# Will this change to a Trainium2 kernel pass its check?

The kernel runs 3 model parts in a row (gptneo, yuan, nllbd) on the 8 cores of one Trainium2 chip. It is written with Tile and Bass and kept as a source tree under src/, which a build step joins into one file. The check builds it, runs it in the instruction-level simulator with the race detector on, and compares the outputs with a reference. The source before the change passes.

## The change

~~~diff
--- a/src/common/arena.py
+++ b/src/common/arena.py
@@ -36,7 +36,8 @@
     )),
     (E, 8192, (*((f"turn{i}", [128, 256], F32) for i in (1, 2, 3, 4)),)),
     (E, 8192, (
-        ("p0", [128, 128, 8], BF16), ("p1", [128, 128, 8], BF16), ("pd0", [128, 8, 128], BF16), ("pd1", [128, 8, 128], BF16),
+        ("p0", [128, 128], F32), ("p1", [128, 128], F32), ("pn", [128, 256], BF16), ("pt", [128, 256], BF16),
+        ("pd", [128, 8, 256], BF16),
     )),
     (E, 8192, (("y1_all", [128, 8, 256], BF16),)),
     (E + 8192, 16384, (("spread", [128, 8, 1024], BF16),)),
@@ -53,8 +54,7 @@
         ("w_o", [128, 16, 256], BF16), ("cos", [128, 128], F32), ("sin", [128, 64], F32),
         ("ms", [128, 1], F32), ("rs", [128, 1], F32), ("q16", [128, 256], BF16), ("v16", [128, 256], BF16),
         ("s_new", [128, 2], F32), ("p_new", [128, 2], F32), ("shift", [128, 2], F32), ("sum", [128, 2], F32), ("tot", [128, 2], F32),
-        ("of8", [128, 8], F32), ("mask", [128, 128], F32), ("inv0", [128, 128], BF16), ("inv1", [128, 128], BF16),
-        ("diag0", [128, 128], BF16), ("diag1", [128, 128], BF16),
+        ("own8", [128, 8], F32), ("rsq", [128, 1], F32), ("diag0", [128, 128], BF16), ("diag1", [128, 128], BF16),
         ("mixt", [128, 256], BF16), ("mixes", [128, 8, 256], BF16), ("y1", [128, 256], BF16),
         ("gb3f", [128, 6, 8], F32), ("own3", [7, 128], BF16), ("wide3", [2, 1024], BF16), ("up3", [4, 128], BF16),
     )),
--- a/src/common/consts.py
+++ b/src/common/consts.py
@@ -11,18 +11,15 @@
     k.pool.memset(at["mhalf"][:, :], -0.5).then_inc(boot, 1)
     k.pool.memset(at["ones"][:, :], 1.0).then_inc(boot, 1)
     k.pool.wait_ge(boot, 4)
-    k.pool.tensor_copy(at["perm"][:, :].rearrange("p (j g i) -> p j g i", j=4, i=2), at["ident"][:, :].rearrange("p (g j i) -> p j g i", j=4, i=2)).then_inc(boot, 1)
-    k.pool.tensor_copy(at["unperm"][:, :].rearrange("p (g j i) -> p g j i", j=4, i=2), at["ident"][:, :].rearrange("p (j g i) -> p g j i", j=4, i=2)).then_inc(boot, 1)
+    k.pool.tensor_copy(at["perm"][:, :].rearrange("p (f g) -> p f g", f=4), at["ident"][:, :].rearrange("p (g f) -> p f g", f=4)).then_inc(boot, 1)
+    k.pool.tensor_copy(at["unperm"][:, :].rearrange("p (g f) -> p g f", f=4), at["ident"][:, :].rearrange("p (f g) -> p g f", f=4)).then_inc(boot, 1)
 def later(k):
-    at, mask = k.at, k.sem["mask"]
+    at = k.at
     k.dve.memset(at["spread"][:, :, :], 0.0).then_inc(k.sem["spread"], 1)
     k.dve.wait_ge(k.sem["boot"], BOOT)
     k.dve.tensor_reduce(
-        at["of8"][:, :], at["ident"][:, :].rearrange("q (p f) -> q f p", f=8), axis=k.x_axis, op=OP.add
-    ).then_inc(mask, 1)
-    k.dve.wait_ge(mask, 1)
-    of8 = at["of8"][:, :].rearrange("p (j i) -> p j i", i=2).unsqueeze(2).broadcast_to([128, 4, 16, 2])
-    k.dve.tensor_copy(at["mask"][:, :].rearrange("p (j g i) -> p j g i", j=4, i=2), of8).then_inc(mask, 1)
+        at["own8"][:, :], at["ident"][:, :].rearrange("q (c p) -> q c p", c=8), axis=k.x_axis, op=OP.add
+    ).then_inc(k.sem["mask"], 1)
 def causal(k, neg):
     mask = k.at["causal"]
     k.pool.memset(mask[:, :], 0.0).then_inc(k.sem["causal"], 1)
--- a/src/common/names.py
+++ b/src/common/names.py
@@ -9,7 +9,7 @@
     "sum_pe", "sum_act", "sum_dve",
     "got_parts", "got_y0t", "got_y0",
     "kt_pe", "kt_act", "kt_dve", "rms", "qkv_pe", "qkv_act", "rot_dve", "qt_pe", "spread",
-    "sc_pe", "pt_pe", "soft_dve0", "soft_act0", "soft_dve1", "soft_act1", "pv_pe", "mix_act", "w_o", "o_pe", "o_act",
+    "sc_pe", "soft_dve", "soft_act", "pv_pe", "mix_act", "w_o", "o_pe", "o_act",
     "got_mix", "got_y1",
     "small3", "pick", "causal", "mem_pe", "mem_act", "mem_dve", "ln", "ln_pe", "ln_act", "ln_dve", "proj_pe", "proj_act", "proj_dve",
     "at_pe", "at_dve", "at_act", "mix3", "merge_pe", "merge", "mlp_pe", "mlp_act", "mlp_dve", "own3", "fin_pe", "fin_dve",
--- a/src/nllbd/memory.py
+++ b/src/nllbd/memory.py
@@ -6,15 +6,14 @@
     for i in range(config.MEM_LOADS, config.MEM_LOADS + 5):
         k.pe.wait_ge(sem[f"ring{i % RING}"], LOAD * (i // RING + 1))
     k.pe.wait_ge(sem["pick"], 1)
-    k.pe.wait_ge(sem["soft_act0"], 2)
-    k.pe.wait_ge(sem["soft_act1"], 2)
-    k.pe.wait_ge(sem["soft_dve0"], 8)
+    k.pe.wait_ge(sem["kt_act"], 16)
+    k.pe.wait_ge(sem["kt_dve"], 16)
     for a in range(3):
         if a == 2:
             k.pe.wait_ge(sem["mem_act"], 1)
-        pe.transposes(k, a % 2, [at["mem"][:, a, t::8] for t in range(8)]).then_inc(sem["mem_pe"], 1)
+        pe.transposes(k, 4 + a % 2, [at["mem"][:, a, t::8] for t in range(8)]).then_inc(sem["mem_pe"], 1)
         out = at["memt"][:, :, a * 128 : a * 128 + 128]
-        tile = k.bank16(a % 2).rearrange("p (t n) -> p t n", t=8)
+        tile = k.bank16(4 + a % 2).rearrange("p (t n) -> p t n", t=8)
         if a % 2:
             k.dve.wait_ge(sem["mem_pe"], a + 1)
             k.dve.tensor_copy(out, tile).then_inc(sem["mem_dve"], 1)
@@ -24,7 +23,7 @@
     k.pe.wait_ge(sem["mem_act"], 2)
     k.pe.wait_ge(sem["mem_dve"], 1)
     everything = slice(0, 128)
-    keys = k.bank[4][:, 0:384]
+    keys = k.bank[6][:, 0:384]
     pe.chain(k, keys, [(at["w_ck"][:, t, :], at["memt"][:, t, :]) for t in range(8)], stop=False, skip_group_check=True)
     for a in range(3):
         row = bias.along_partitions(k, at["own3"], 4, everything)
@@ -33,10 +32,10 @@
     for a in range(3):
         pairs = [(at["memt"][:, t, a * 128 : a * 128 + 128], at["w_cv"][:, t, :]) for t in range(8)]
         pairs.append(bias.along_columns(k, at["own3"], 5, everything))
-        mm = pe.chain(k, k.bank[5][:, a * 128 : a * 128 + 128], pairs)
+        mm = pe.chain(k, k.bank[7][:, a * 128 : a * 128 + 128], pairs)
     mm.then_inc(sem["mem_pe"], 1)
     k.act.wait_ge(sem["mem_pe"], 4)
     k.act.activation(at["kct"][:, :], keys, ACT.Copy).then_inc(sem["mem_act"], 1)
     k.dve.wait_ge(sem["mem_pe"], 5)
-    k.dve.tensor_copy(at["vc"][:, :], k.bank[5][:, 0:384]).then_inc(sem["mem_dve"], 1)
+    k.dve.tensor_copy(at["vc"][:, :], k.bank[7][:, 0:384]).then_inc(sem["mem_dve"], 1)
 
--- a/src/schedule.py
+++ b/src/schedule.py
@@ -10,9 +10,8 @@
 from src.yuan import load as yuan_load
 def store(k):
     flat = [k.at[f"y{i}_all"][:, :, :].rearrange("p a c -> p (a c)") for i in range(3)]
-    rows = k.outs[0][:, :].rearrange("(g j i) c -> j g i c", j=4, i=2)
-    for j in range(4):
-        k.act.dma_start(rows[j, :, :, :], flat[0][32 * j : 32 * j + 32, :])
+    for f in range(4):
+        k.act.dma_start(k.outs[0][f::4, :], flat[0][32 * f : 32 * f + 32, :])
     k.sp.dma_start(k.outs[2][:, :], flat[2])
     k.sp.dma_start(k.outs[1][:, :], flat[1])
 def gptneo_layer(k):
@@ -42,12 +41,9 @@
             keys.emit(k, n)
         if n >= 2:
             scores.emit(k, n - 2)
-        if n == 20:
-            soft.emit(k, 0)
-    soft.emit(k, 1)
+    soft.emit(k)
     memory.emit(k)
-    for h in range(2):
-        values.emit(k, h)
+    values.emit(k)
     output.emit(k)
 def nllbd_layer(k):
     at, sem = k.at, k.sem
--- a/src/yuan/keys.py
+++ b/src/yuan/keys.py
@@ -2,13 +2,14 @@
 from src.common.names import ACT, LOAD, RING
 from src.yuan import config
 def emit(k, n):
-    at, sem, i = k.at, k.sem, config.KEY_LOADS + n
+    at, sem, i, bank = k.at, k.sem, config.KEY_LOADS + n, 4 + n % 4
     k.pe.wait_ge(sem[f"ring{i % RING}"], LOAD * (i // RING + 1))
-    k.pe.wait_ge(sem["kt_dve" if n % 2 else "kt_act"], n // 2)
+    if n >= 4:
+        k.pe.wait_ge(sem["kt_dve" if n % 2 else "kt_act"], n // 2 - 1)
     tiles = [at["kv"][:, n, r * 128 : r * 128 + 128] for r in range(8)]
-    pe.transposes(k, 6 + n % 2, tiles).then_inc(sem["kt_pe"], 1)
-    out = at["kt"][:, n, :].rearrange("p (f r c) -> p f r c", f=8, r=8)
-    tile = k.bank16(6 + n % 2).rearrange("p (r c f) -> p f r c", f=8, r=8)
+    pe.transposes(k, bank, tiles).then_inc(sem["kt_pe"], 1)
+    out = at["kt"][:, n, :].rearrange("p (c r s) -> p c r s", c=8, r=8)
+    tile = k.bank16(bank).rearrange("p (r c s) -> p c r s", c=8, r=8)
     if n % 2:
         k.dve.wait_ge(sem["kt_pe"], n + 1)
         k.dve.tensor_copy(out, tile).then_inc(sem["kt_dve"], 1)
--- a/src/yuan/load.py
+++ b/src/yuan/load.py
@@ -1,6 +1,5 @@
-def block(past, n):
-    head = past[:, n // 16, :, :].rearrange("(g f) (p r) e -> g p f (r e)", f=8, r=8)
-    return head[n % 16, :, :, :]
+def blocks(past):
+    return past[:, :, :, :].rearrange("(g f) h (p r) e -> g (f h p) (r e)", f=4, r=8)
 def projections(k):
     out = []
     for c, n in enumerate("qkv"):
@@ -8,11 +7,11 @@
         out += [(k.at["w_qkv"][:, c, r : r + 2, :], src[:, r : r + 2, :], None) for r in (0, 2, 4, 6)]
     return out
 def keys(k):
-    past = k.ins["yuan_k_past"][:, :, :, :]
-    return [(k.at["kv"][:, n, :], block(past, n), None if n else ("got_y0t", 16)) for n in range(32)]
+    past = blocks(k.ins["yuan_k_past"])
+    return [(k.at["kv"][:, n, :], past[n, :, :], None if n else ("got_y0t", 16)) for n in range(32)]
 def values(k):
-    past = k.ins["yuan_v_past"][:, :, :, :]
-    return [(k.at["kv"][:, n, :], block(past, n), ("kt_pe", n + 1)) for n in range(32)]
+    past = blocks(k.ins["yuan_v_past"])
+    return [(k.at["kv"][:, n, :], past[n, :, :], ("kt_pe", n + 1)) for n in range(32)]
 def small(k):
     cos, sin = k.ins["yuan_cos"][0:1, :], k.ins["yuan_sin"][0:1, :]
     return [(k.at["turns"][:, 64 * i : 64 * i + 64], src) for i, src in enumerate((cos, cos, sin))]
--- a/src/yuan/output.py
+++ b/src/yuan/output.py
@@ -2,11 +2,11 @@
 from src.common.names import ACT
 def emit(k):
     at, sem = k.at, k.sem
-    k.pool.wait_ge(sem["mix_act"], 2)
+    k.pool.wait_ge(sem["mix_act"], 1)
     exchange.gather(k, at["mixes"][:, :, :], at["mixt"][:, :], "got_mix")
     k.pe.wait_ge(sem["w_o"], 16 * 4)
     k.pe.wait_ge(sem["qkv_act"], 1)
-    acc = k.bank[0][:, 0:256]
+    acc = k.bank[3][:, 0:256]
     k.pe.matmul(acc, at["unperm"][:, :], at["y0"][:, :], start=True, stop=False)
     k.pe.wait_ge(sem["got_mix"], exchange.ALL)
     for t in range(16):
--- a/src/yuan/project.py
+++ b/src/yuan/project.py
@@ -1,6 +1,7 @@
 from src.common import exchange
 from src.common.names import ACT, BF16, LOAD, OP, RING
 from src.yuan import config
+BANKS = 3, 0, 1
 def emit(k):
     at, sem = k.at, k.sem
     k.dve.wait_ge(sem["got_y0t"], exchange.ALL)
@@ -11,6 +12,8 @@
     ).then_inc(sem["rms"], 1)
     k.pool.wait_ge(sem["rms"], 2)
     k.pool.tensor_tensor(at["rs"][:, :], at["ms"][:, :], at["mhalf"][:, :], OP.pow).then_inc(sem["rms"], 1)
+    k.dve.wait_ge(sem["rms"], 3)
+    k.dve.tensor_scalar(at["rsq"][:, :], at["rs"][:, :], config.SCALE, None, op0=OP.mult).then_inc(sem["rms"], 1)
     k.pe.wait_ge(sem["got_y0t"], exchange.ALL)
     for t in range(16):
         xt = at["msgs0"][:, t // 2, t % 2 * 64 : t % 2 * 64 + 64].bitcast(BF16)
@@ -19,10 +22,10 @@
             if t % 4 == 0:
                 k.pe.wait_ge(sem[f"ring{i % RING}"], LOAD * (i // RING + 1))
             w = at["w_qkv"][:, c, t // 2, t % 2 * 256 : t % 2 * 256 + 256]
-            mm = k.pe.matmul(k.bank[3 + c][:, 0:256], xt, w, start=t == 0, stop=t == 15)
+            mm = k.pe.matmul(k.bank[BANKS[c]][:, 0:256], xt, w, start=t == 0, stop=t == 15)
             if t == 15:
                 mm.then_inc(sem["qkv_pe"], 1)
     k.act.wait_ge(sem["rms"], 3)
     k.act.wait_ge(sem["qkv_pe"], 3)
-    k.act.activation(at["v16"][:, :], k.bank[5][:, 0:256], ACT.Copy, scale=at["rs"][:, :]).then_inc(sem["qkv_act"], 1)
+    k.act.activation(at["v16"][:, :], k.bank[BANKS[2]][:, 0:256], ACT.Copy, scale=at["rs"][:, :]).then_inc(sem["qkv_act"], 1)
 
--- a/src/yuan/rotate.py
+++ b/src/yuan/rotate.py
@@ -1,11 +1,11 @@
 from src.common.names import OP
+from src.yuan.project import BANKS
 SPREAD, SCORE = 9, 13
-def products(k, bank, t1, t2):
+def products(k, bank, rs, t1, t2):
     at, d = k.at, k.sem["rot_dve"]
     x = bank[:, 0:256].rearrange("p (h t e) -> p h t e", h=2, t=2)
     cos = at["cos"][:, :].unsqueeze(1).broadcast_to([128, 2, 128])
     sin = at["sin"][:, :].unsqueeze(1).broadcast_to([128, 2, 64])
-    rs = at["rs"][:, 0:1]
     k.dve.scalar_tensor_tensor(t1, bank[:, 0:256].rearrange("p (h e) -> p h e", h=2), rs, cos, OP.mult, OP.mult).then_inc(d, 1)
     k.dve.scalar_tensor_tensor(t2[:, :, 0, :], x[:, :, 1, :], rs, sin, OP.mult, OP.mult).then_inc(d, 1)
     k.dve.scalar_tensor_tensor(t2[:, :, 1, :], x[:, :, 0, :], rs, sin, OP.mult, OP.mult).then_inc(d, 1)
@@ -17,9 +17,9 @@
     at, sem, d = k.at, k.sem, k.sem["rot_dve"]
     split = lambda name: at[name][:, :].rearrange("p (h t e) -> p h t e", h=2, t=2)
     k.dve.wait_ge(sem["vec_dve"], 3)
-    k.dve.wait_ge(sem["rms"], 3)
+    k.dve.wait_ge(sem["rms"], 4)
     k.dve.wait_ge(sem["qkv_pe"], 1)
-    products(k, k.bank[3], at["turn1"][:, :].rearrange("p (h e) -> p h e", h=2), split("turn2"))
+    products(k, k.bank[BANKS[0]], at["rsq"][:, 0:1], at["turn1"][:, :].rearrange("p (h e) -> p h e", h=2), split("turn2"))
     k.dve.wait_ge(d, 3)
     halves(k, split("q16"), split("turn1"), split("turn2"))
     k.pe.wait_ge(d, 5)
@@ -28,7 +28,7 @@
             k.bank16(2)[:, h * 128 : h * 128 + 128], at["q16"][:, h * 128 : h * 128 + 128], at["ident"][:, :]
         ).then_inc(sem["qt_pe"], 1)
     k.dve.wait_ge(sem["qkv_pe"], 2)
-    products(k, k.bank[4], at["turn3"][:, :].rearrange("p (h e) -> p h e", h=2), split("turn4"))
+    products(k, k.bank[BANKS[1]], at["rs"][:, 0:1], at["turn3"][:, :].rearrange("p (h e) -> p h e", h=2), split("turn4"))
     k.dve.wait_ge(sem["qt_pe"], 2)
     k.dve.wait_ge(sem["spread"], 1)
     k.dve.tensor_copy(at["spread"][:, :, 0::33], k.bank16(2)[:, 0:256].rearrange("p (w m) -> p w m", m=32)).then_inc(d, 1)
--- a/src/yuan/scores.py
+++ b/src/yuan/scores.py
@@ -1,17 +1,18 @@
 from src.yuan import rotate
 def emit(k, n):
-    at, sem, h, g = k.at, k.sem, n // 16, n % 16
+    at, sem = k.at, k.sem
     if n == 0:
         k.pe.wait_ge(sem["rot_dve"], rotate.SPREAD)
+        k.pe.wait_ge(sem["qkv_act"], 1)
     k.pe.wait_ge(sem["kt_dve" if n % 2 else "kt_act"], n // 2 + 1)
-    for m in (2 * g, 2 * g + 1):
-        for j in range(4):
-            f = 2 * j + m % 2
+    for h in range(2):
+        for f in range(4):
+            c = 2 * f + h
             mm = k.pe.matmul(
-                k.bank[h][32 * j : 32 * j + 32, 0:128],
-                at["spread"][:, 4 * h + j, m * 32 : m * 32 + 32], at["kt"][:, n, f * 128 : f * 128 + 128],
-                start=m == 0, stop=m == 31, tile_position=(0, 32 * j),
+                k.bank[h][32 * f : 32 * f + 32, 0:128],
+                at["spread"][:, 4 * h + f, n * 32 : n * 32 + 32], at["kt"][:, n, c * 128 : c * 128 + 128],
+                start=n == 0, stop=n == 31, tile_position=(0, 32 * f),
             )
-    if g == 15:
-        mm.then_inc(sem["sc_pe"], 1)
+        if n == 31:
+            mm.then_inc(sem["sc_pe"], 1)
 
--- a/src/yuan/soft.py
+++ b/src/yuan/soft.py
@@ -1,44 +1,39 @@
 from src.common import softmax
 from src.common.names import ACT, OP
-from src.yuan import config, rotate
-def emit(k, h):
-    at, sem, d, a = k.at, k.sem, k.sem[f"soft_dve{h}"], k.sem[f"soft_act{h}"]
-    new, shift, tot = at["s_new"][:, h : h + 1], at["shift"][:, h : h + 1], at["tot"][:, h : h + 1]
-    p8, scale = at[f"p{h}"], config.SCALE
-    scores = k.bank[h][:, 0:128]
-    k.dve.wait_ge(sem["sc_pe"], h + 1)
+from src.yuan import rotate
+EXPANDED, DIAGONAL = 17, 19
+def emit(k):
+    at, sem, d, a = k.at, k.sem, k.sem["soft_dve"], k.sem["soft_act"]
+    col = lambda name, h: at[name][:, h : h + 1]
+    scores = [k.bank[h][:, 0:128] for h in range(2)]
     k.dve.wait_ge(sem["rot_dve"], rotate.SCORE)
-    k.dve.reduce_max(shift, scores, axis=k.x_axis).then_inc(d, 1)
-    k.dve.wait_ge(d, 1)
-    k.dve.tensor_scalar(shift, shift, new, -scale, op0=OP.max, op1=OP.mult).then_inc(d, 1)
-    k.act.wait_ge(d, 2)
-    softmax.exp(k, p8[:, :, :], scores.unsqueeze(2).broadcast_to([128, 128, 8]), shift, scale, at["sum"][:, h : h + 1], a)
-    k.act.activation(at["p_new"][:, h : h + 1], new, ACT.Exp, bias=shift, scale=scale).then_inc(a, 1)
-    k.dve.wait_ge(a, 2)
-    k.dve.tensor_scalar(
-        tot, at["sum"][:, h : h + 1], 0.125, at["p_new"][:, h : h + 1], op0=OP.mult, op1=OP.add
-    ).then_inc(d, 1)
-    k.dve.wait_ge(d, 3)
-    k.dve.reciprocal(tot, tot).then_inc(d, 1)
-    k.dve.wait_ge(d, 4)
-    k.dve.tensor_scalar(at[f"inv{h}"][:, :], at["ident"][:, :], tot, None, op0=OP.mult).then_inc(d, 1)
-    k.dve.tensor_scalar(
-        at[f"diag{h}"][:, :], at["unperm"][:, :], at["p_new"][:, h : h + 1], tot,
-        op0=OP.mult, op1=OP.mult,
-    ).then_inc(d, 1)
-    k.pe.wait_ge(d, 5)
-    for r in range(8):
-        mm = k.pe.matmul(
-            k.bank[4 + 2 * h + r // 4][:, r % 4 * 128 : r % 4 * 128 + 128],
-            p8[:, r * 16 : r * 16 + 16, :].rearrange("p a b -> p (a b)"), at[f"inv{h}"][:, :],
-        )
-        if r % 4 == 3:
-            mm.then_inc(sem["pt_pe"], 1)
-    k.dve.wait_ge(sem["mask"], 2)
-    for half in range(2):
-        k.dve.wait_ge(sem["pt_pe"], 2 * h + half + 1)
-        k.dve.tensor_tensor(
-            at[f"pd{h}"][:, 4 * half : 4 * half + 4, :], k.bank[4 + 2 * h + half][:, :].rearrange("p (r c) -> p r c", r=4),
-            at["mask"][:, :].unsqueeze(1).broadcast_to([128, 4, 128]), OP.mult,
+    for h in range(2):
+        k.dve.wait_ge(sem["sc_pe"], h + 1)
+        k.dve.reduce_max(col("shift", h), scores[h], axis=k.x_axis).then_inc(d, 1)
+    for h in range(2):
+        k.dve.wait_ge(d, h + 1)
+        k.dve.tensor_scalar(col("shift", h), col("shift", h), col("s_new", h), -1.0, op0=OP.max, op1=OP.mult).then_inc(d, 1)
+    for h in range(2):
+        k.act.wait_ge(d, h + 3)
+        softmax.exp(k, at[f"p{h}"][:, :], scores[h], col("shift", h), 1.0, col("sum", h), a)
+        k.act.activation(col("p_new", h), col("s_new", h), ACT.Exp, bias=col("shift", h)).then_inc(a, 1)
+    k.dve.wait_ge(a, 4)
+    k.dve.tensor_tensor(at["tot"][:, :], at["sum"][:, :], at["p_new"][:, :], OP.add).then_inc(d, 1)
+    k.dve.wait_ge(d, 5)
+    k.dve.reciprocal(at["tot"][:, :], at["tot"][:, :]).then_inc(d, 1)
+    k.dve.wait_ge(d, 6)
+    for h in range(2):
+        out = at["pn"][:, :].rearrange("p (r h s) -> p h r s", r=8, h=2)[:, h, :, :]
+        k.dve.tensor_scalar(
+            out, at[f"p{h}"][:, :].rearrange("p (r s) -> p r s", r=8), col("tot", h), None, op0=OP.mult
+        ).then_inc(d, 1)
+    k.dve.wait_ge(d, 8)
+    k.dve.transpose(at["pt"][:, :], at["pn"][:, :]).then_inc(d, 1)
+    k.dve.wait_ge(d, 9)
+    for c in range(8):
+        k.dve.tensor_scalar(at["pd"][:, c, :], at["pt"][:, :], at["own8"][:, c : c + 1], None, op0=OP.mult).then_inc(d, 1)
+    for h in range(2):
+        k.dve.tensor_scalar(
+            at[f"diag{h}"][:, :], at["unperm"][:, :], col("p_new", h), col("tot", h), op0=OP.mult, op1=OP.mult
         ).then_inc(d, 1)
 
--- a/src/yuan/values.py
+++ b/src/yuan/values.py
@@ -1,26 +1,26 @@
 from src.common.names import ACT, LOAD, RING
-from src.yuan import config
-def emit(k, h):
+from src.yuan import config, soft
+def emit(k):
     at, sem = k.at, k.sem
-    bank = k.bank[2 + h]
-    k.pe.wait_ge(sem["qkv_act"], 1)
-    k.pe.wait_ge(sem[f"soft_dve{h}"], 6)
-    k.pe.matmul(
-        bank[:, 0:128], at["v16"][:, h * 128 : h * 128 + 128], at[f"diag{h}"][:, :], start=True, stop=False,
-        skip_group_check=True,
-    )
-    k.pe.wait_ge(sem[f"soft_dve{h}"], 8)
-    for g in range(16):
-        i = config.VALUE_LOADS + 16 * h + g
+    mix = k.bank[2][:, 0:256].rearrange("p (h g f) -> p g f h", h=2, f=4)
+    k.pe.wait_ge(sem["soft_dve"], soft.EXPANDED)
+    for g in range(32):
+        i = config.VALUE_LOADS + g
         k.pe.wait_ge(sem[f"ring{i % RING}"], LOAD * (i // RING + 1))
         for r in range(8):
-            weights = at[f"pd{h}"][:, r, :].rearrange("p (j g i) -> p j g i", j=4, i=2)
-            mm = k.pe.matmul(
-                bank[:, 8 * g : 8 * g + 8].rearrange("p (j i) -> p j i", i=2),
-                at["kv"][:, 16 * h + g, r * 128 : r * 128 + 128], weights[:, :, g, :],
-                start=False, stop=g == 15 and r == 7, skip_group_check=True,
+            weights = at["pd"][:, :, r * 32 + g].rearrange("p (f h) -> p f h", h=2)
+            k.pe.matmul(
+                mix[:, g, :, :], at["kv"][:, g, r * 128 : r * 128 + 128], weights,
+                start=g == 0 and r == 0, stop=False, skip_group_check=True,
             )
+    k.pe.wait_ge(sem["qkv_act"], 1)
+    k.pe.wait_ge(sem["soft_dve"], soft.DIAGONAL)
+    for h in range(2):
+        mm = k.pe.matmul(
+            k.bank[2][:, h * 128 : h * 128 + 128], at["v16"][:, h * 128 : h * 128 + 128], at[f"diag{h}"][:, :],
+            start=False, stop=h == 1, skip_group_check=True,
+        )
     mm.then_inc(sem["pv_pe"], 1)
-    k.act.wait_ge(sem["pv_pe"], h + 1)
-    k.act.activation(at["mixt"][:, h * 128 : h * 128 + 128], bank[:, 0:128], ACT.Copy).then_inc(sem["mix_act"], 1)
+    k.act.wait_ge(sem["pv_pe"], 1)
+    k.act.activation(at["mixt"][:, :], k.bank[2][:, 0:256], ACT.Copy).then_inc(sem["mix_act"], 1)
 
~~~

## Review

The diff rewrites the tile table in src/common/arena.py: p0 and p1 become F32, pn, pt and pd are new, and own8 and rsq stand in place of of8, mask, inv0 and inv1. This look, from that hunk, asks at which offsets these tiles lie and which other tiles share the same bytes.

~~~text
$ cat -n src/common/arena.py | sed -n '1,80p'
1	from math import prod
2	from src.common.names import BF16, F32
3	BASE, END = 16512, 229344
4	A = BASE
5	B = A + 65536
6	D = B + 65536
7	E = D + 24576
8	LANES = (
9	    (A, 65536, (("w_up", [128, 16, 1024], BF16), ("w_down", [128, 8, 2048], BF16))),
10	    (B + 40960, 24576, (
11	        ("x", [128, 2048], BF16), ("h", [128, 2048], BF16), ("ht", [128, 16, 128], BF16),
12	        ("hidt", [128, 8, 128], BF16), ("part", [128, 8, 256], BF16), ("parts", [128, 8, 256], BF16),
13	        ("b_up", [1, 1024], BF16),
14	    )),
15	    (B + 40960, 512, (("y0sq", [128, 256], BF16),)),
16	    (A, 65536, (("kv", [128, 32, 1024], BF16),)),
17	    (B, 65536, (("kt", [128, 32, 1024], BF16),)),
18	    (B, 2048, (("gb3", [6, 1024], BF16),)),
19	    (D, 24576, (("w_qkv", [128, 3, 8, 512], BF16),)),
20	    (D, 24576, (
21	        ("mem", [128, 3, 1024], BF16), ("memt", [128, 8, 384], BF16), ("w_ck", [128, 8, 128], BF16),
22	        ("w_cv", [128, 8, 128], BF16), ("kct", [128, 384], BF16), ("vc", [128, 384], BF16),
23	        ("pick", [8, 8, 128], BF16), ("causal", [128, 128], BF16),
24	    )),
25	    (B, 65536, (
26	        ("w_att", [128, 4, 8, 128], BF16), ("w_out", [128, 2, 8, 1024], BF16), ("w_up3", [128, 8, 512], BF16),
27	        ("w_down3", [128, 4, 1024], BF16),
28	    )),
29	    (A, 65536, (
30	        ("h3", [128, 1024], BF16), ("ht3", [128, 8, 128], BF16), ("stats3", [128, 2, 6], F32), ("mv3", [128, 2], F32),
31	        ("rstd3", [128, 1], F32), ("qkt", [128, 256], BF16), ("qct", [128, 128], BF16), ("v3", [128, 128], BF16),
32	        ("p3", [128, 2, 384], F32), ("pn3", [128, 2, 384], BF16), ("pt3", [128, 2, 384], BF16), ("shift3", [128, 2], F32),
33	        ("tot3", [128, 2], F32), ("mixt3", [128, 128], BF16), ("mixtc", [128, 128], BF16), ("x2", [128, 1024], F32),
34	        ("x3", [128, 1024], F32), ("hidt3", [128, 512], BF16), ("part3", [128, 8, 128], BF16), ("x3_own", [128, 128], F32),
35	        ("y2", [128, 128], BF16),
36	    )),
37	    (E, 8192, (*((f"turn{i}", [128, 256], F32) for i in (1, 2, 3, 4)),)),
38	    (E, 8192, (
39	        ("p0", [128, 128, 8], BF16), ("p1", [128, 128, 8], BF16), ("pd0", [128, 8, 128], BF16), ("pd1", [128, 8, 128], BF16),
40	    )),
41	    (E, 8192, (("y1_all", [128, 8, 256], BF16),)),
42	    (E + 8192, 16384, (("spread", [128, 8, 1024], BF16),)),
43	    (E + 8192, 16384, (
44	        ("mixes3", [128, 8, 128], BF16), ("mixesc", [128, 8, 128], BF16), ("parts3", [128, 8, 128], BF16),
45	        ("y2_all", [128, 8, 128], BF16),
46	    )),
47	    (E + 24576, END - E - 24576, (
48	        ("ident", [128, 128], BF16), ("perm", [128, 128], BF16), ("unperm", [128, 128], BF16), ("ones", [1, 128], BF16), ("mhalf", [128, 1], F32),
49	        ("gb_rows", [32, 128], BF16), ("gb", [128, 32], F32), ("b_down", [1, 256], BF16),
50	        ("g_next", [1, 256], BF16), ("turns", [1, 192], BF16), ("g_next32", [128, 2], F32), ("stats", [128, 4, 6], F32), ("mv", [128, 2], F32),
51	        ("rstd", [128, 1], F32), ("x_own", [128, 256], BF16), ("y0", [128, 256], BF16),
52	        ("msg0", [128, 129], F32), ("msgs0", [128, 8, 129], F32), ("y0_all", [128, 8, 256], BF16),
53	        ("w_o", [128, 16, 256], BF16), ("cos", [128, 128], F32), ("sin", [128, 64], F32),
54	        ("ms", [128, 1], F32), ("rs", [128, 1], F32), ("q16", [128, 256], BF16), ("v16", [128, 256], BF16),
55	        ("s_new", [128, 2], F32), ("p_new", [128, 2], F32), ("shift", [128, 2], F32), ("sum", [128, 2], F32), ("tot", [128, 2], F32),
56	        ("of8", [128, 8], F32), ("mask", [128, 128], F32), ("inv0", [128, 128], BF16), ("inv1", [128, 128], BF16),
57	        ("diag0", [128, 128], BF16), ("diag1", [128, 128], BF16),
58	        ("mixt", [128, 256], BF16), ("mixes", [128, 8, 256], BF16), ("y1", [128, 256], BF16),
59	        ("gb3f", [128, 6, 8], F32), ("own3", [7, 128], BF16), ("wide3", [2, 1024], BF16), ("up3", [4, 128], BF16),
60	    )),
61	)
62	def spots():
63	    out = {}
64	    for base, room, tensors in LANES:
65	        at = base
66	        for name, shape, dtype in tensors:
67	            out[name] = (at, shape, dtype)
68	            at += -(-prod(shape[1:]) * (4 if dtype == F32 else 2) // 32) * 32
69	        assert at <= base + room, (tensors[0][0], at - base, room)
70	    return out
71	def place(nc, name, offset, shape, dtype):
72	    return nc.alloc_sbuf_tensor_at(name, shape, dtype, offset=offset)
~~~

The arena lines show p0, p1, pn, pt and pd would share base E with turn1 to turn4 and with y1_all, mem shares D with w_qkv, and kv shares A with w_up. This look at src/yuan/rotate.py, a file of the diff, asks which rotate steps read the turn tiles, rs, banks 3 and 4 and which count each step gives.

~~~text
$ cat -n src/yuan/rotate.py | sed -n '1,60p'
1	from src.common.names import OP
2	SPREAD, SCORE = 9, 13
3	def products(k, bank, t1, t2):
4	    at, d = k.at, k.sem["rot_dve"]
5	    x = bank[:, 0:256].rearrange("p (h t e) -> p h t e", h=2, t=2)
6	    cos = at["cos"][:, :].unsqueeze(1).broadcast_to([128, 2, 128])
7	    sin = at["sin"][:, :].unsqueeze(1).broadcast_to([128, 2, 64])
8	    rs = at["rs"][:, 0:1]
9	    k.dve.scalar_tensor_tensor(t1, bank[:, 0:256].rearrange("p (h e) -> p h e", h=2), rs, cos, OP.mult, OP.mult).then_inc(d, 1)
10	    k.dve.scalar_tensor_tensor(t2[:, :, 0, :], x[:, :, 1, :], rs, sin, OP.mult, OP.mult).then_inc(d, 1)
11	    k.dve.scalar_tensor_tensor(t2[:, :, 1, :], x[:, :, 0, :], rs, sin, OP.mult, OP.mult).then_inc(d, 1)
12	def halves(k, out, t1, t2):
13	    d = k.sem["rot_dve"]
14	    k.dve.tensor_tensor(out[:, :, 0, :], t1[:, :, 0, :], t2[:, :, 0, :], OP.subtract).then_inc(d, 1)
15	    k.dve.tensor_tensor(out[:, :, 1, :], t1[:, :, 1, :], t2[:, :, 1, :], OP.add).then_inc(d, 1)
16	def emit(k):
17	    at, sem, d = k.at, k.sem, k.sem["rot_dve"]
18	    split = lambda name: at[name][:, :].rearrange("p (h t e) -> p h t e", h=2, t=2)
19	    k.dve.wait_ge(sem["vec_dve"], 3)
20	    k.dve.wait_ge(sem["rms"], 3)
21	    k.dve.wait_ge(sem["qkv_pe"], 1)
22	    products(k, k.bank[3], at["turn1"][:, :].rearrange("p (h e) -> p h e", h=2), split("turn2"))
23	    k.dve.wait_ge(d, 3)
24	    halves(k, split("q16"), split("turn1"), split("turn2"))
25	    k.pe.wait_ge(d, 5)
26	    for h in range(2):
27	        k.pe.transpose(
28	            k.bank16(2)[:, h * 128 : h * 128 + 128], at["q16"][:, h * 128 : h * 128 + 128], at["ident"][:, :]
29	        ).then_inc(sem["qt_pe"], 1)
30	    k.dve.wait_ge(sem["qkv_pe"], 2)
31	    products(k, k.bank[4], at["turn3"][:, :].rearrange("p (h e) -> p h e", h=2), split("turn4"))
32	    k.dve.wait_ge(sem["qt_pe"], 2)
33	    k.dve.wait_ge(sem["spread"], 1)
34	    k.dve.tensor_copy(at["spread"][:, :, 0::33], k.bank16(2)[:, 0:256].rearrange("p (w m) -> p w m", m=32)).then_inc(d, 1)
35	    k.dve.wait_ge(d, 8)
36	    halves(k, split("turn1"), split("turn3"), split("turn4"))
37	    k.dve.wait_ge(d, 11)
38	    k.dve.tensor_tensor(at["turn2"][:, :], at["q16"][:, :], at["turn1"][:, :], OP.mult).then_inc(d, 1)
39	    k.dve.wait_ge(d, 12)
40	    k.dve.tensor_reduce(
41	        at["s_new"][:, :], at["turn2"][:, :].rearrange("p (h e) -> p h e", h=2), axis=k.x_axis, op=OP.add
42	    ).then_inc(d, 1)
~~~

The rotate lines gave rot_dve 8 after the second products call, 9 after the spread copy and 13 after s_new, with banks 3, 4 and 2 read on the way. This look at src/schedule.py, also in the diff, asks in what order project, rotate, keys, scores, soft, memory and values are emitted and what stands before them.

~~~text
$ cat -n src/schedule.py | sed -n '1,80p'
1	from src.common import bias, consts, exchange, stream
2	from src.gptneo import down, finish, load, norm, up
3	from src.nllbd import attend, memory, merge, mlp, project as nllbd_project
4	from src.nllbd import config as nllbd
5	from src.nllbd import finish as nllbd_finish
6	from src.nllbd import load as nllbd_load
7	from src.nllbd import norm as nllbd_norm
8	from src.nllbd import vectors as nllbd_vectors
9	from src.yuan import keys, output, project, rotate, scores, soft, values, vectors
10	from src.yuan import load as yuan_load
11	def store(k):
12	    flat = [k.at[f"y{i}_all"][:, :, :].rearrange("p a c -> p (a c)") for i in range(3)]
13	    rows = k.outs[0][:, :].rearrange("(g j i) c -> j g i c", j=4, i=2)
14	    for j in range(4):
15	        k.act.dma_start(rows[j, :, :, :], flat[0][32 * j : 32 * j + 32, :])
16	    k.sp.dma_start(k.outs[2][:, :], flat[2])
17	    k.sp.dma_start(k.outs[1][:, :], flat[1])
18	def gptneo_layer(k):
19	    stream.batch(k, "rows", load.rows(k), k.act)
20	    stream.batch(k, "small", load.small(k), k.act)
21	    loads = load.up(k) + yuan_load.projections(k) + load.down(k) + yuan_load.keys(k) + nllbd_load.memory(k)
22	    stream.feed(k, 0, loads + yuan_load.values(k) + nllbd_load.loads(k))
23	    consts.make(k)
24	    norm.emit(k)
25	    stream.batch(k, "cos", yuan_load.small(k), k.pool)
26	    stream.batch(k, "small3", nllbd_load.small(k), k.pool)
27	    consts.later(k)
28	    up.emit(k)
29	    down.emit(k)
30	    vectors.emit(k)
31	    nllbd_vectors.emit(k)
32	    finish.emit(k)
33	def yuan_layer(k):
34	    project.emit(k)
35	    rotate.emit(k)
36	    bias.make(k)
37	    consts.causal(k, nllbd.NEG)
38	    stream.batch(k, "w_o", yuan_load.w_o(k), k.pool)
39	    exchange.gather(k, k.at["y0_all"][:, :, :], k.at["y0"][:, :], "got_y0")
40	    for n in range(34):
41	        if n < 32:
42	            keys.emit(k, n)
43	        if n >= 2:
44	            scores.emit(k, n - 2)
45	        if n == 20:
46	            soft.emit(k, 0)
47	    soft.emit(k, 1)
48	    memory.emit(k)
49	    for h in range(2):
50	        values.emit(k, h)
51	    output.emit(k)
52	def nllbd_layer(k):
53	    at, sem = k.at, k.sem
54	    x = at["y1_all"][:, 0:4, :].rearrange("p a c -> p (a c)")
55	    k.dve.wait_ge(sem["got_y1"], exchange.ALL)
56	    k.pe.wait_ge(sem["got_y1"], exchange.ALL)
57	    k.pe.wait_ge(sem["causal"], 2)
58	    nllbd_norm.emit(k, 0, x)
59	    nllbd_project.own(k)
60	    k.pe.wait_ge(sem["proj_act"], 1)
61	    k.pe.wait_ge(sem["proj_dve"], 1)
62	    attend.emit(k, 0, at["qkt"][:, 0:128], at["qkt"][:, 128:256], [at["v3"]], at["mixt3"][:, :], at["mixes3"][:, :, :], "got_mix3")
63	    merge.emit(k, 0, at["mixes3"], "got_mix3", x, at["x2"])
64	    nllbd_norm.emit(k, 1, at["x2"])
65	    nllbd_project.cross(k)
66	    k.pe.wait_ge(sem["proj_act"], 2)
67	    vc = [at["vc"][:, j * 128 : j * 128 + 128] for j in range(3)]
68	    attend.emit(k, 1, at["qct"][:, :], at["kct"][:, :], vc, at["mixtc"][:, :], at["mixesc"][:, :, :], "got_mixc")
69	    merge.emit(k, 1, at["mixesc"], "got_mixc", at["x2"], at["x3"])
70	    nllbd_finish.own_columns(k)
71	    nllbd_norm.emit(k, 2, at["x3"])
72	    mlp.up(k)
73	    mlp.down(k)
74	    nllbd_finish.emit(k)
75	def run(k):
76	    with k.tc.tile_critical(name="layers"):
77	        gptneo_layer(k)
78	        yuan_layer(k)
79	        nllbd_layer(k)
80	        k.pool.wait_ge(k.sem["sent"], 9 * exchange.SENT)
~~~

The diff moves project to banks 3, 0 and 1, key transposes to banks 4 to 7 and memory to banks 4 to 7, and one DVE transpose is new. This grep over src asks which lines name a bank, the perm tiles, the mask semaphore or a transpose, so that earlier and later holders can be found.

~~~text
$ grep -rnE 'bank|perm"|"mask"|transpose|own8|of8' src
src/gptneo/down.py:13:                k.bank[n][:, :], at["hidt"][:, j, :], at["w_down"][:, j, n * 512 : n * 512 + 512],
src/gptneo/down.py:22:            k.act.activation(out, k.bank[n][:, :], ACT.Copy).then_inc(sem["down_act"], 1)
src/gptneo/down.py:25:            k.dve.tensor_copy(out, k.bank[n][:, :]).then_inc(sem["down_dve"], 1)
src/gptneo/norm.py:13:    k.pe.transpose(k.bank16(4)[:, 0:32], at["gb_rows"][:, :], at["ident"][0:32, 0:32]).then_inc(sem["n1_pe"], 1)
src/gptneo/norm.py:15:    k.dve.tensor_copy(at["gb"][:, :], k.bank16(4)[:, 0:32]).then_inc(sem["n1_dve"], 1)
src/gptneo/norm.py:19:        k.pe.transpose(
src/gptneo/norm.py:20:            k.bank16(t // 4)[:, t % 4 * 128 : t % 4 * 128 + 128], at["h"][:, t * 128 : t * 128 + 128], at["ident"][:, :]
src/gptneo/norm.py:30:            out, tile = at["ht"][:, t, :], k.bank16(q)[:, t % 4 * 128 : t % 4 * 128 + 128]
src/gptneo/up.py:15:                k.bank[4 + j // 4][:, j % 4 * 128 : j % 4 * 128 + 128],
src/gptneo/up.py:22:            k.bank[4 + j // 4][:, j % 4 * 128 : j % 4 * 128 + 128],
src/gptneo/up.py:31:            at["hidt"][:, 4 * half : 4 * half + 4, :], k.bank[4 + half][:, :].rearrange("p (j n) -> p j n", j=4),
src/gptneo/finish.py:5:    acc = k.bank[4][:, 0:256]
src/gptneo/finish.py:6:    k.pe.matmul(acc, at["perm"][:, :], at["x_own"][:, :], start=True, stop=False)
src/gptneo/finish.py:10:        mm = k.pe.matmul(acc, at["perm"][:, :], at["parts"][:, r, :], start=False, stop=r == 7)
src/gptneo/finish.py:21:        k.pe.transpose(
src/gptneo/finish.py:22:            k.bank16(5)[:, i * 128 : i * 128 + 128], at["y0"][:, i::2], at["ident"][:, :]
src/gptneo/finish.py:28:            at["msg0"][:, i * 64 : i * 64 + 64].bitcast(BF16), k.bank16(5)[:, i * 128 : i * 128 + 128],
src/nllbd/norm.py:13:        pe.transposes(k, 6 + half, tiles).then_inc(sem["ln_pe"], 1)
src/nllbd/norm.py:19:        out, tile = at["ht3"][:, t, :], k.bank16(6 + t // 4)[:, t % 4 * 128 : t % 4 * 128 + 128]
src/nllbd/mlp.py:12:                k.bank[0][:, j * 128 : j * 128 + 128], at["w_up3"][:, t, j * 128 : j * 128 + 128], at["ht3"][:, t, :],
src/nllbd/mlp.py:17:            k, k.bank[0][:, j * 128 : j * 128 + 128], [bias.along_partitions(k, at["up3"], j, slice(0, 128))],
src/nllbd/mlp.py:22:    k.act.activation(at["hidt3"][:, :], k.bank[0][:, :], ACT.Relu).then_inc(sem["mlp_act"], 1)
src/nllbd/mlp.py:28:        pe.chain(k, k.bank[2 + n][:, :], pairs).then_inc(sem["mlp_pe"], 1)
src/nllbd/mlp.py:31:    k.act.activation(part[:, 0:512], k.bank[2][:, :], ACT.Copy).then_inc(sem["mlp_act"], 1)
src/nllbd/mlp.py:33:    k.dve.tensor_copy(part[:, 512:1024], k.bank[3][:, :]).then_inc(sem["mlp_dve"], 1)
src/nllbd/project.py:5:def transposed(k, u, w, row, place):
src/nllbd/project.py:7:    out = k.bank[0][:, place * 128 : place * 128 + 128]
src/nllbd/project.py:16:    transposed(k, 0, 0, 0, 0)
src/nllbd/project.py:17:    transposed(k, 0, 1, 1, 1).then_inc(sem["proj_pe"], 1)
src/nllbd/project.py:20:    pe.chain(k, k.bank[1][:, 0:128], pairs).then_inc(sem["proj_pe"], 1)
src/nllbd/project.py:22:    k.act.activation(at["qkt"][:, :], k.bank[0][:, 0:256], ACT.Copy).then_inc(sem["proj_act"], 1)
src/nllbd/project.py:24:    k.dve.tensor_copy(at["v3"][:, :], k.bank[1][:, 0:128]).then_inc(sem["proj_dve"], 1)
src/nllbd/project.py:26:    transposed(k, 1, 3, 3, 0).then_inc(k.sem["proj_pe"], 1)
src/nllbd/project.py:28:    k.act.activation(k.at["qct"][:, :], k.bank[0][:, 0:128], ACT.Copy).then_inc(k.sem["proj_act"], 1)
src/nllbd/merge.py:10:        pe.chain(k, k.bank[4 + n][:, :], pairs, stop=False)
src/nllbd/merge.py:17:            mm = pe.chain(k, k.bank[4 + n][:, :], [pair], start=False, stop=t == 7)
src/nllbd/merge.py:24:            k.act.activation(out[:, cols], k.bank[4][:, :], ACT.Copy).then_inc(sem["merge"], 1)
src/nllbd/merge.py:27:            k.dve.tensor_copy(out[:, cols], k.bank[5][:, :]).then_inc(sem["merge"], 1)
src/nllbd/merge.py:30:            k.dve.tensor_tensor(out[:, cols], k.bank[4 + n][:, :], x[:, cols], OP.add).then_inc(sem["merge"], 1)
src/nllbd/vectors.py:8:        mm = vectors.columns(k, k.bank[3][:, 6 * t : 6 * t + 6], at["gb3"], 8, t)
(98 lines in all)
~~~

The schedule lines put vectors and nllbd vectors before project, soft.emit(k, 0) inside the key loop at n == 20, which the diff takes out of it, and all keys before memory and values; the bank grep stopped at nllbd/vectors.py line 8, which uses bank 3. This grep over src/yuan asks which other lines, in yuan, name a bank.

~~~text
$ grep -rnE 'bank|rms|mask|vec_dve' src/yuan
src/yuan/soft.py:8:    scores = k.bank[h][:, 0:128]
src/yuan/soft.py:32:            k.bank[4 + 2 * h + r // 4][:, r % 4 * 128 : r % 4 * 128 + 128],
src/yuan/soft.py:37:    k.dve.wait_ge(sem["mask"], 2)
src/yuan/soft.py:41:            at[f"pd{h}"][:, 4 * half : 4 * half + 4, :], k.bank[4 + 2 * h + half][:, :].rearrange("p (r c) -> p r c", r=4),
src/yuan/soft.py:42:            at["mask"][:, :].unsqueeze(1).broadcast_to([128, 4, 128]), OP.mult,
src/yuan/output.py:9:    acc = k.bank[0][:, 0:256]
src/yuan/values.py:5:    bank = k.bank[2 + h]
src/yuan/values.py:9:        bank[:, 0:128], at["v16"][:, h * 128 : h * 128 + 128], at[f"diag{h}"][:, :], start=True, stop=False,
src/yuan/values.py:19:                bank[:, 8 * g : 8 * g + 8].rearrange("p (j i) -> p j i", i=2),
src/yuan/values.py:25:    k.act.activation(at["mixt"][:, h * 128 : h * 128 + 128], bank[:, 0:128], ACT.Copy).then_inc(sem["mix_act"], 1)
src/yuan/project.py:7:    k.dve.tensor_reduce(at["ms"][:, :], at["msgs0"][:, :, 128], axis=k.x_axis, op=OP.add).then_inc(sem["rms"], 1)
src/yuan/project.py:8:    k.dve.wait_ge(sem["rms"], 1)
src/yuan/project.py:11:    ).then_inc(sem["rms"], 1)
src/yuan/project.py:12:    k.pool.wait_ge(sem["rms"], 2)
src/yuan/project.py:13:    k.pool.tensor_tensor(at["rs"][:, :], at["ms"][:, :], at["mhalf"][:, :], OP.pow).then_inc(sem["rms"], 1)
src/yuan/project.py:22:            mm = k.pe.matmul(k.bank[3 + c][:, 0:256], xt, w, start=t == 0, stop=t == 15)
src/yuan/project.py:25:    k.act.wait_ge(sem["rms"], 3)
src/yuan/project.py:27:    k.act.activation(at["v16"][:, :], k.bank[5][:, 0:256], ACT.Copy, scale=at["rs"][:, :]).then_inc(sem["qkv_act"], 1)
src/yuan/vectors.py:8:    vectors.spread(k, k.bank[5][:, 0:192], at["turns"][:, :])
src/yuan/vectors.py:10:        mm = vectors.columns(k, k.bank[5][:, 192 + i : 193 + i], at["g_next"], 2, i)
src/yuan/vectors.py:13:    k.dve.tensor_copy(at["cos"][:, :], k.bank[5][:, 0:128]).then_inc(sem["vec_dve"], 1)
src/yuan/vectors.py:14:    k.dve.tensor_copy(at["sin"][:, :], k.bank[5][:, 128:192]).then_inc(sem["vec_dve"], 1)
src/yuan/vectors.py:15:    k.dve.tensor_copy(at["g_next32"][:, :], k.bank[5][:, 192:194]).then_inc(sem["vec_dve"], 1)
src/yuan/scores.py:11:                k.bank[h][32 * j : 32 * j + 32, 0:128],
src/yuan/rotate.py:3:def products(k, bank, t1, t2):
src/yuan/rotate.py:5:    x = bank[:, 0:256].rearrange("p (h t e) -> p h t e", h=2, t=2)
src/yuan/rotate.py:9:    k.dve.scalar_tensor_tensor(t1, bank[:, 0:256].rearrange("p (h e) -> p h e", h=2), rs, cos, OP.mult, OP.mult).then_inc(d, 1)
src/yuan/rotate.py:19:    k.dve.wait_ge(sem["vec_dve"], 3)
src/yuan/rotate.py:20:    k.dve.wait_ge(sem["rms"], 3)
src/yuan/rotate.py:22:    products(k, k.bank[3], at["turn1"][:, :].rearrange("p (h e) -> p h e", h=2), split("turn2"))
src/yuan/rotate.py:28:            k.bank16(2)[:, h * 128 : h * 128 + 128], at["q16"][:, h * 128 : h * 128 + 128], at["ident"][:, :]
src/yuan/rotate.py:31:    products(k, k.bank[4], at["turn3"][:, :].rearrange("p (h e) -> p h e", h=2), split("turn4"))
src/yuan/rotate.py:34:    k.dve.tensor_copy(at["spread"][:, :, 0::33], k.bank16(2)[:, 0:256].rearrange("p (w m) -> p w m", m=32)).then_inc(d, 1)
src/yuan/keys.py:11:    tile = k.bank16(6 + n % 2).rearrange("p (r c f) -> p f r c", f=8, r=8)
~~~

The printed part of the bank list left src/common unlisted. This grep over src/common asks which lines there name a bank, the mask semaphore, a DVE transpose or the boot count.

~~~text
$ grep -rnE 'bank|"mask"|transpose|def |BOOT|then_inc|wait_ge' src/common
src/common/bias.py:1:def make(k):
src/common/bias.py:2:    k.pool.wait_ge(k.sem["qkv_pe"], 3)
src/common/bias.py:5:    ).then_inc(k.sem["pick"], 1)
src/common/bias.py:6:def along_columns(k, rows, i, cols):
src/common/bias.py:9:def along_partitions(k, rows, i, cols):
src/common/kit.py:4:    def __init__(self, tc, ins, outs):
src/common/kit.py:10:        self.bank = [tc.nc.alloc_psum_tensor(f"bank{i}", [128, 512], names.F32) for i in range(8)]
src/common/kit.py:12:    def bank16(self, i):
src/common/kit.py:13:        return self.bank[i][:, :].bitcast(names.BF16)
src/common/arena.py:56:        ("of8", [128, 8], F32), ("mask", [128, 128], F32), ("inv0", [128, 128], BF16), ("inv1", [128, 128], BF16),
src/common/arena.py:62:def spots():
src/common/arena.py:71:def place(nc, name, offset, shape, dtype):
src/common/stream.py:3:def feed(k, first, loads):
src/common/stream.py:6:            k.sp.wait_ge(k.sem[gate[0]], gate[1])
src/common/stream.py:8:            k.sp.wait_ge(k.sem[f"ring{(i - AHEAD) % RING}"], LOAD * ((i - AHEAD) // RING + 1))
src/common/stream.py:9:        k.sp.dma_start(dst, src).then_inc(k.sem[f"ring{i % RING}"], LOAD)
src/common/stream.py:10:def batch(k, sem, loads, engine):
src/common/stream.py:12:        engine.dma_start(dst, src).then_inc(k.sem[sem], 16)
src/common/names.py:7:    "boot", "mask", "rows", "small", "cos", "vec_pe", "vec_dve", "sent",
src/common/consts.py:2:BOOT = 6
src/common/consts.py:3:def make(k):
src/common/consts.py:5:    k.pool.memset(at["ident"][:, :], 1.0).then_inc(boot, 1)
src/common/consts.py:6:    k.pool.wait_ge(boot, 1)
src/common/consts.py:10:    ).then_inc(boot, 1)
src/common/consts.py:11:    k.pool.memset(at["mhalf"][:, :], -0.5).then_inc(boot, 1)
src/common/consts.py:12:    k.pool.memset(at["ones"][:, :], 1.0).then_inc(boot, 1)
src/common/consts.py:13:    k.pool.wait_ge(boot, 4)
src/common/consts.py:14:    k.pool.tensor_copy(at["perm"][:, :].rearrange("p (j g i) -> p j g i", j=4, i=2), at["ident"][:, :].rearrange("p (g j i) -> p j g i", j=4, i=2)).then_inc(boot, 1)
src/common/consts.py:15:    k.pool.tensor_copy(at["unperm"][:, :].rearrange("p (g j i) -> p g j i", j=4, i=2), at["ident"][:, :].rearrange("p (j g i) -> p g j i", j=4, i=2)).then_inc(boot, 1)
src/common/consts.py:16:def later(k):
src/common/consts.py:17:    at, mask = k.at, k.sem["mask"]
src/common/consts.py:18:    k.dve.memset(at["spread"][:, :, :], 0.0).then_inc(k.sem["spread"], 1)
src/common/consts.py:19:    k.dve.wait_ge(k.sem["boot"], BOOT)
src/common/consts.py:22:    ).then_inc(mask, 1)
src/common/consts.py:23:    k.dve.wait_ge(mask, 1)
src/common/consts.py:25:    k.dve.tensor_copy(at["mask"][:, :].rearrange("p (j g i) -> p j g i", j=4, i=2), of8).then_inc(mask, 1)
src/common/consts.py:26:def causal(k, neg):
src/common/consts.py:28:    k.pool.memset(mask[:, :], 0.0).then_inc(k.sem["causal"], 1)
src/common/consts.py:29:    k.pool.wait_ge(k.sem["causal"], 1)
src/common/consts.py:32:    ).then_inc(k.sem["causal"], 1)
(62 lines in all)
~~~

The lists show three DVE copies in yuan/vectors.py that raise vec_dve and read bank 5, finish using banks 4 and 5, and down using banks by n. Hazards: banks 0, 1, 4, 5 against those earlier readers, rms counts, own8 without its wait, DVE transpose shape, start flags in bank 2. This look at project.py, from the diff's BANKS, asks what the PE waits on before filling them.

~~~text
$ cat -n src/yuan/project.py | sed -n '1,28p'
1	from src.common import exchange
2	from src.common.names import ACT, BF16, LOAD, OP, RING
3	from src.yuan import config
4	def emit(k):
5	    at, sem = k.at, k.sem
6	    k.dve.wait_ge(sem["got_y0t"], exchange.ALL)
7	    k.dve.tensor_reduce(at["ms"][:, :], at["msgs0"][:, :, 128], axis=k.x_axis, op=OP.add).then_inc(sem["rms"], 1)
8	    k.dve.wait_ge(sem["rms"], 1)
9	    k.dve.tensor_scalar(
10	        at["ms"][:, :], at["ms"][:, :], 1.0 / config.WIDTH, config.EPS, op0=OP.mult, op1=OP.add
11	    ).then_inc(sem["rms"], 1)
12	    k.pool.wait_ge(sem["rms"], 2)
13	    k.pool.tensor_tensor(at["rs"][:, :], at["ms"][:, :], at["mhalf"][:, :], OP.pow).then_inc(sem["rms"], 1)
14	    k.pe.wait_ge(sem["got_y0t"], exchange.ALL)
15	    for t in range(16):
16	        xt = at["msgs0"][:, t // 2, t % 2 * 64 : t % 2 * 64 + 64].bitcast(BF16)
17	        for c in range(3):
18	            i = config.W_LOADS + 4 * c + t // 4
19	            if t % 4 == 0:
20	                k.pe.wait_ge(sem[f"ring{i % RING}"], LOAD * (i // RING + 1))
21	            w = at["w_qkv"][:, c, t // 2, t % 2 * 256 : t % 2 * 256 + 256]
22	            mm = k.pe.matmul(k.bank[3 + c][:, 0:256], xt, w, start=t == 0, stop=t == 15)
23	            if t == 15:
24	                mm.then_inc(sem["qkv_pe"], 1)
25	    k.act.wait_ge(sem["rms"], 3)
26	    k.act.wait_ge(sem["qkv_pe"], 3)
27	    k.act.activation(at["v16"][:, :], k.bank[5][:, 0:256], ACT.Copy, scale=at["rs"][:, :]).then_inc(sem["qkv_act"], 1)
~~~

This look at src/gptneo/finish.py, named by the bank list for banks 4 and 5, asks which engine reads these banks and whether that read precedes the got_y0t exchange that the key transposes now depend on.

~~~text
$ cat -n src/gptneo/finish.py | sed -n '1,40p'
1	from src.common import exchange
2	from src.common.names import ACT, BF16, OP
3	def emit(k):
4	    at, sem = k.at, k.sem
5	    acc = k.bank[4][:, 0:256]
6	    k.pe.matmul(acc, at["perm"][:, :], at["x_own"][:, :], start=True, stop=False)
7	    k.pe.matmul(acc, at["ones"][:, :], at["b_down"][:, :], start=False, stop=False)
8	    k.pe.wait_ge(sem["got_parts"], exchange.ALL)
9	    for r in range(8):
10	        mm = k.pe.matmul(acc, at["perm"][:, :], at["parts"][:, r, :], start=False, stop=r == 7)
11	    mm.then_inc(sem["sum_pe"], 1)
12	    k.dve.wait_ge(sem["sum_pe"], 1)
13	    k.dve.tensor_copy(at["y0"][:, :], acc).then_inc(sem["sum_dve"], 1)
14	    k.act.wait_ge(sem["sum_dve"], 1)
15	    k.act.activation(
16	        at["y0sq"][:, :], at["y0"][:, :], ACT.Square, accum_out=at["msg0"][:, 128:129]
17	    ).then_inc(sem["sum_act"], 1)
18	    k.pe.wait_ge(sem["sum_dve"], 1)
19	    k.pe.wait_ge(sem["vec_dve"], 4)
20	    for i in range(2):
21	        k.pe.transpose(
22	            k.bank16(5)[:, i * 128 : i * 128 + 128], at["y0"][:, i::2], at["ident"][:, :]
23	        ).then_inc(sem["sum_pe"], 1)
24	    k.dve.wait_ge(sem["vec_dve"], 3)
25	    k.dve.wait_ge(sem["sum_pe"], 3)
26	    for i in range(2):
27	        k.dve.tensor_scalar(
28	            at["msg0"][:, i * 64 : i * 64 + 64].bitcast(BF16), k.bank16(5)[:, i * 128 : i * 128 + 128],
29	            at["g_next32"][:, i : i + 1], None, op0=OP.mult,
30	        ).then_inc(sem["sum_dve"], 1)
31	    k.pool.wait_ge(sem["sum_act"], 1)
32	    k.pool.wait_ge(sem["sum_dve"], 3)
33	    exchange.gather(k, at["msgs0"][:, :, :], at["msg0"][:, :], "got_y0t")
~~~

The new values.py sets start on the first matmul of bank 2 alone, for 8 of 256 columns, and soft.py uses a DVE transpose. This grep over docs asks which pages say what the start flag clears, what a DVE transpose does to blocks, and what orders one engine's own writes and reads.

~~~text
$ grep -rnE 'start=|start flag|accumulat|32x32|32 ?x ?32|same engine|race detector|in order|pending' docs
(library or docs, not printed)
~~~

The finish lines have DVE reading banks 4 and 5 before the pool's got_y0t gather, and project.py line 14 waits on got_y0t, so banks 4, 5 follow. docs/trainium-docs/engines/02-vector-engine.md lines 333 to 354 came up for held Vector instructions. What makes an instruction held, and what pair hangs?

~~~text
$ cat -n docs/trainium-docs/engines/02-vector-engine.md | sed -n '312,362p'
(library or docs, not printed)
~~~

The section holds no hang for tiles that all start at partition 0. The docs page engines/06-advanced-details.md lines 153 to 159 named has_written bits. Which bytes does start reset, and does the Vector transpose work in 32 by 32 blocks?

~~~text
$ grep -rnE 'has_written|start=True|start_flag|zero region|2 ?K(i)?B zero|vector\.transpose|32×32|completes in order|in-order|later instruction.*(earlier|semaphore)|semaphore.*earlier instr' docs
(library or docs, not printed)
~~~

The page memories/02-psum.md lines 13 and 14 say start clears the has_written bits, not the data, of a whole bank in the quadrants the matmul writes, and engines/05-dma-engines.md line 485 gives 32 by 32 blocks for the DVE transpose. Still open is own8, read by DVE without a mask wait. Does lib/concourse state how the race detector orders one engine's earlier write behind a later semaphore?

~~~text
$ grep -rnE 'program order|in.order complet|complet[a-z]* in (program )?order|happens.before|vector.clock|same.engine.*(race|order|semaphore|wait)|race.*same.engine|earlier instructions? (on|of) (the|that) (same )?engine|unwaited' lib/concourse
(library or docs, not printed)
~~~

The last grep did not show how the race detector orders DVE's write of own8 before its read in soft without a mask wait, so that hazard stays open. The question left is whether the changed kernel passes the check.

## Verdict

1. The change permutes batches as 4g+f, keeps q in bank 3, moves k and v to banks 0 and 1, rotates key transposes through banks 4 to 7 and builds pd by a DVE transpose.
2. Earlier users of banks 4 and 5: finish.py lines 13, 19 and 27 to 33 put those reads before got_y0t, and project.py line 14 waits on it before the keys.
3. Scores overwrite banks 0 and 1. SPREAD, 9, follows rot_dve 8 in rotate.py (six product increments and two of halves), so k is read; the added qkv_act wait covers v16. Both close.
4. Key bank reuse: n//2-1 is the count after the copy of load n-4. Memory waits for 16 and 16, so the banks are free.
5. Bank 2: start is set for 8 columns, yet 02-psum.md says it clears the has_written bits of the whole bank in the written quadrants, so the first later write to each column overwrites. Closed.
6. soft_dve: 2+2+1+1+2+1+8 gives EXPANDED 17, and 2 more give DIAGONAL 19. rms 4 follows rsq.
7. Layout: 32 by 32 blocks give partition f,h,s and column r*32+g, matching the kv load and own8. p0 to pd need 512*4+4096=6144 bytes of 8192, and rot_dve 13 follows the turn reads.
8. Open: own8 loses its mask wait, though later DVE waits stand between; bank 7's vc read against nllbd norm, gates in nllbd load and the remaining users of changed semaphores were not read. These likely hold. The own8 read weighs most and likely comes out ordered.

Forecast: passes.

## The check

~~~text
tile_stack_gptneo_yuan_nllbd.py: 39 modules, 1025 lines
Relative error of output 0 in the simulator: 2.730e-03
Relative error of output 1 in the simulator: 3.980e-03
Relative error of output 2 in the simulator: 6.486e-03
1 passed
~~~

## What the pass rests on

The check printed 1 passed, with errors of 2.730e-03, 3.980e-03 and 6.486e-03, so the changed kernel passes; this does not show why. The diff puts k into bank 0, which scores overwrites. Without the SPREAD wait in scores.py, does the check report an unordered access to bank 0 or spread?

The rot_dve wait for SPREAD, 9, in src/yuan/scores.py now guards two things: the spread tile that PE reads, and k in bank 0, which the DVE products read at counts 6 to 8 before scores overwrites that bank. Before its first score PE also waits for rot_dve 5, qkv_act 1 and kt_act 1. Those lines likely do not follow the second products call or the spread copy. Without the wait, the first scores should race with the DVE on bank 0 or on spread.

~~~diff
--- a/src/yuan/scores.py
+++ b/src/yuan/scores.py
@@ -2,7 +2,6 @@
 def emit(k, n):
     at, sem = k.at, k.sem
     if n == 0:
-        k.pe.wait_ge(sem["rot_dve"], rotate.SPREAD)
         k.pe.wait_ge(sem["qkv_act"], 1)
     k.pe.wait_ge(sem["kt_dve" if n % 2 else "kt_act"], n // 2 + 1)
     for h in range(2):
~~~

Data race: the build likely succeeds and the race detector should stop the run with RaceCondition, on the PE score matmul against a DVE access to bank 0 or to spread.

~~~text
tile_stack_gptneo_yuan_nllbd.py: 39 modules, 1024 lines
E   concourse.bass_interp.WorkerRaceCondition: Worker process crashed during simulation: 1 (exit code 1), 2 (exit code 1), 3 (exit code 1), 4 (exit code 1), 5 (exit code 1), 6 (exit code 1), 7 (exit code 1), 8 (exit code 1)
E   Worker 1 raised bass_rust.RaceCondition: Single-core race (core 0)
E   READ(timed_kernel/spread_151) without proper synchronization with prior op WRITE(timed_kernel/spread_151) which is DVE instruction #42, but this READ is only synchronized with DVE instructions through #38.
E   Prior Instruction I-1022 : DVE TensorCopy wait:S[spread]>=1 out=[dt.bfloat16@timed_kernel/spread_151_set:[[8192, 128], [1024, 8], [33, 32]]] in=[dt.bfloat16@bank2_set:[[1024, 128], [1, 256]]]  update:S[rot_dve]++1 layer=timed_kernel
E   Current Instruction I-1078 :  PE Matmult wait:S[kt_act]>=1 out=[dt.float32@bank0_set:[[512, 32], [1, 128]]] in=[dt.bfloat16@timed_kernel/kt_105_set:[[32768, 128], [1, 128]], dt.bfloat16@timed_kernel/spread_151_set:[[8192, 128], [1, 32]]] start_tensor_calc=True stop_tensor_calc=False tile_size=(128, 32) tile_position=(0, 0)  layer=timed_kernel
E   Prior WRITE AP: PhysicalAccessPattern(ap=[[8192, 128], [1024, 8], [33, 32]], offset=0, dtype=dt.bfloat16, dynamic_ap_info=None, memref='timed_kernel/spread_151', memsetref='timed_kernel/spread_151_set', shape_register=None, bass_ap=None)
E   Current READ AP: PhysicalAccessPattern(ap=[[8192, 128], [1, 32]], offset=0, dtype=dt.bfloat16, dynamic_ap_info=None, memref='timed_kernel/spread_151', memsetref='timed_kernel/spread_151_set', shape_register=None, bass_ap=None)
E   Shadow view of prior WRITE:563
E   Shadow view of current READ:575
E   Prior Instruction Traceback:
E     File "test_sim_stack_gptneo_yuan_nllbd.py", line 1161, in test_tile_stack_gptneo_yuan_nllbd
E       _rtest()
E     File "test_sim_stack_gptneo_yuan_nllbd.py", line 867, in test_tile_stack_gptneo_yuan_nllbd
E       _ret = tile_stack_gptneo_yuan_nllbd_kernel(tc, ins, outs)
E     File "src/main.py:13, in tile_stack_gptneo_yuan_nllbd_kernel
E       schedule__run(k)
E     File "src/schedule.py:74, in schedule__run
E       schedule__yuan_layer(k)
E     File "src/schedule.py:34, in schedule__yuan_layer
E       yuan_rotate__emit(k)
E     File "src/yuan/rotate.py:34, in yuan_rotate__emit
E       k.dve.tensor_copy(at["spread"][:, :, 0::33], k.bank16(2)[:, 0:256].rearrange("p (w m) -> p w m", m=32)).then_inc(d, 1)
E   Current Instruction Traceback:
E     File "test_sim_stack_gptneo_yuan_nllbd.py", line 1161, in test_tile_stack_gptneo_yuan_nllbd
E       _rtest()
E     File "test_sim_stack_gptneo_yuan_nllbd.py", line 867, in test_tile_stack_gptneo_yuan_nllbd
E       _ret = tile_stack_gptneo_yuan_nllbd_kernel(tc, ins, outs)
E     File "src/main.py:13, in tile_stack_gptneo_yuan_nllbd_kernel
E       schedule__run(k)
E     File "src/schedule.py:74, in schedule__run
E       schedule__yuan_layer(k)
E     File "src/schedule.py:43, in schedule__yuan_layer
E       yuan_scores__emit(k, n - 2)
E     File "src/yuan/scores.py:10, in yuan_scores__emit
E       mm = k.pe.matmul(
E   caused by RuntimeError: in instruction I-1078: OpDebugInfo(OpDebugInfoData { op_name: None, tensorizer_id: None, filename: Some("tile_stack_gptneo_yuan_nllbd.py"), lineno: Some(819), bass_funcname: Some("yuan_scores__emit"), kernel_name: Some("test_tile_stack_gptneo_yuan_nllbd:timed_kernel"), 
E   (The other workers' errors are in this exception's `raised`, and on stderr.)
1 failed
~~~

## Why

In src/yuan/scores.py, PE waits for rot_dve 9 before its first score matmul, as it did before the change. In src/yuan/rotate.py, counts 6 to 8 mark the DVE products that read k, which the change moves to bank 0, and count 9 marks the copy into spread. With that wait the changed kernel passed. Without it, worker 1 raised RaceCondition: PE's read of spread was synchronized with DVE instructions only through #38, while the copy was #42. The report names spread, so the runs do not isolate the reuse of bank 0, own8's read without a mask wait or the new counts. To carry away: score matmuls held behind the rot_dve count of the copy into spread passed; with that wait removed from the changed kernel, a score matmul's read of spread raced.

Read before the verdict: src/common/arena.py:1-80, src/yuan/rotate.py:1-60, src/schedule.py:1-80, src/yuan/project.py:1-28, src/gptneo/finish.py:1-40, docs/trainium-docs/engines/02-vector-engine.md:312-362.
